# Will this change to a Trainium2 kernel pass its check?

The kernel runs 3 model parts in a row (tinyllama, hgrn, minicpm2) on the 8 cores of one Trainium2 chip. It is written with Tile and Bass and kept as a source tree under src/, which a build step joins into one file. The check builds it, runs it in the instruction-level simulator with the race detector on, and compares the outputs with a reference. The source before the change passes.

## The change

~~~diff
--- a/src/hgrn/plan.py
+++ b/src/hgrn/plan.py
@@ -15,7 +15,7 @@
     ("xg2_allT", 768, "upA", "tail"), ("xg2_allD", 3328, "qkv3", "proj3"),
     ("row4", 512, "gatesB", "proj3", 4), ("hid2", 1024, "gatesB", "up3", 4),
     ("part2", 4096, "tail", "up3", 3), ("part2T", 768, "tail", "up3"),
-    ("recv2A", 4096, "upA", "up3"), ("recv2T", 768, "upA", "qkv3"), ("recv2B", 4096, "qkv3", "up3"), ("recv2D", 3328, "qkv3", "up3"),
+    ("recv2A", 4096, "qkv3", "up3"), ("recv2T", 768, "upA", "qkv3"), ("recv2B", 4096, "qkv3", "up3"), ("recv2D", 3328, "qkv3", "up3"),
     ("y1", 1536, "proj2", "fin3"), ("x3", 100, "proj2", "up3"), ("x3_all", 832, "upA", "qkv3"),
 ]
 def rows_192(name):
--- a/src/minicpm2/plan.py
+++ b/src/minicpm2/plan.py
@@ -27,11 +27,11 @@
     w = ins["minicpm2_w_down"].rearrange("(k p) n -> p k n", p=120)
     return [(t[:, k, at : at + 512], w[:, k, at : at + 512]) for k in range(4) for at in range(0, 1536, 512)]
 LOADS = [
-    Load("k_past", "tail", "qkv3", _past("minicpm2_k_past")),
-    Load("wq3", "tail", "qkv3", by_ktiles(KT, 320, 4, lambda ins: [(at, ins["minicpm2_w_" + x]) for at, x in ((0, "q"), (192, "k"), (256, "v"))])),
+    Load("k_past", "gatesB", "tail", _past("minicpm2_k_past")),
+    Load("wq3", "gatesB", "qkv3", by_ktiles(KT, 320, 4, lambda ins: [(at, ins["minicpm2_w_" + x]) for at, x in ((0, "q"), (192, "k"), (256, "v"))])),
     Load("v_past", "tail", "mix", _past("minicpm2_v_past")),
     Load("wp3", "tail", "proj3", rows_192("minicpm2_w_o_own")),
-    Load("wgu3", "scores", "up3", by_ktiles(KT, 960, 1, lambda ins: [(0, ins["minicpm2_w_gate"]), (480, ins["minicpm2_w_up"])])),
+    Load("wgu3", "qkv3", "up3", by_ktiles(KT, 960, 1, lambda ins: [(0, ins["minicpm2_w_gate"]), (480, ins["minicpm2_w_up"])])),
     Load("wd3", "mix", "up3", [([120, 4, 1536], _down)]),
 ]
 EXCHANGES = {
--- a/src/schedule.py
+++ b/src/schedule.py
@@ -15,9 +15,9 @@
     ("mixA", "mixB", "xg1A", "xg1 sums A", "mixC", "xg1B", "xg1 sums B", "xg1C", "xg1 sums C"),
     (
         "part1A", "y0A", "y0 sums A", "part1B", "part1C", "y0B", "y0 sums B", "zA", "y0C", "y0 sums C", "zB", "xg2A",
-        "xg2 sums A", "zT", "xg2T", "xg2 sums T", "xg2B", "xg2 sums B", "zD", "part2A", "part2T", "x3",
+        "xg2 sums A", "zT", "xg2T", "xg2 sums T", "xg2B", "xg2 sums B", "zD", "part2T", "x3",
     ),
-    ("xg2D", "xg2 sums D", "part2B", "m", "x4", "part2D", "y2"),
+    ("xg2D", "xg2 sums D", "part2B", "m", "x4", "part2D", "part2A", "y2"),
 )
 UP, DOWN = (6, 0, 1, 2), (3, 4, 5)
 ORDERED = {getattr(mybir.EngineType, e) for e in ("PE", "Activation", "DVE", "Pool", "SP")}
@@ -35,8 +35,7 @@
         with tc.manual_schedule(engines=ORDERED):
             start(cx)
             tinyllama(cx)
-            hgrn(cx)
-            minicpm2(cx)
+            minicpm2(cx, hgrn(cx))
             cx.exchange.finish()
 def start(cx):
     consts.warm(cx)
@@ -84,15 +83,19 @@
     go(mlp1.down(cx, A, DOWN))
     some(scale, 1)
     up, summed = mlp1.up(cx, C, UP, scale), finish1.reduce(cx, A, 3)
-    for unit in range(3):
+    for piece in range(3):
         last = some(up, 1)
-        p2.finish_gates(cx, 2 * unit)
-        p2.finish_gates(cx, 2 * unit + 1)
+        p2.finish_gates(cx, piece)
     cx.stream.hold(last)
+    some(summed, 1)
+    p2.finish_gates(cx, 3)
     go(summed)
 def hgrn(cx):
     cx.stream.feed("wgu2_rest", "wd2")
-    go(mlp1.down(cx, B, DOWN), mlp1.down(cx, C, DOWN))
+    go(mlp1.down(cx, B, DOWN))
+    for piece in (4, 5):
+        p2.finish_gates(cx, piece)
+    go(mlp1.down(cx, C, DOWN))
     gated, summed = gates.run(cx, A, (6, 0, 1, 2, 4)), finish1.reduce(cx, B, 5)
     some(gated, 2)
     some(summed, 1)
@@ -100,7 +103,10 @@
     stored = finish1.store(cx, A, (3, 5))
     some(stored, 2)
     go(finish1.reduce(cx, C, 3))
-    go(gates.run(cx, B, (6, 0, 1, 2, 4)), scan.run(cx, B, [B]))
+    gated = gates.run(cx, B, (6, 0, 1, 2, 4))
+    cx.stream.hold(some(gated, 1))
+    cx.stream.feed("wq3", "k_past")
+    go(gated, scan.run(cx, B, [B]))
     a, sent, up = project2.run(cx, A, A, 3), scan.run(cx, C, [TAIL, BODY]), mlp2.up(cx, A, (3, 4), mlp2.row(cx, A))
     some(a, 2)
     gated = gates.run(cx, C, (5, 6, 0, 1, 2))
@@ -109,36 +115,44 @@
     some(sent, 1)
     qkv3.prepare(cx)
     go(stored, finish1.store(cx, B, (3, 5)))
-    stored = finish1.store(cx, C, (5, 6))
+    some(up, 2)
+    projected, turning = project2.run(cx, TAIL, C, 6), cache.turn(cx, (2, 5))
+    cx.stream.hold(some(projected, 1))
+    cx.stream.feed("v_past", "wp3")
+    go(projected, up, project2.run(cx, B, B, 5), sent)
+    few, scale = mlp2.few(cx, TAIL, (0, 1)), mlp2.row(cx, B)
+    some(few, 1)
+    some(turning, 2)
+    go(few)
+    some(scale, 1)
+    up, stored = mlp2.up(cx, B, (3, 4), scale), finish1.store(cx, C, (0, 1))
+    some(turning, 2)
     some(stored, 2)
     some(up, 2)
-    go(project2.run(cx, TAIL, C, 6), stored)
-    go(up, project2.run(cx, B, B, 5), sent, mlp2.down(cx, A, (2, 3, 4)))
-    few, scale, turning = mlp2.few(cx, TAIL, (0, 1)), mlp2.row(cx, B), cache.turn(cx, (0, 1, 2, 3))
-    cx.stream.hold(some(few, 1))
-    cx.stream.feed("wq3", "k_past", "v_past", "wp3")
-    go(few)
-    some(scale, 1)
-    go(mlp2.up(cx, B, (4, 5), scale), finish2.reduce(cx, TAIL, TAIL, 6), turning)
-def minicpm2(cx):
+    go(finish2.reduce(cx, TAIL, TAIL, 6), turning, stored)
+    return up
+def minicpm2(cx, b):
     asking, scored, mixed = qkv3.run(cx), scores.run(cx), mix.run(cx)
     cx.stream.hold(some(asking, 1))
+    cx.stream.feed("wgu3")
     go(project2.run(cx, BODY, C, 6), asking)
-    cx.stream.feed("wgu3")
     some(scored, 1)
-    go(mlp2.down(cx, B, (4, 5, 6)), scored)
+    go(b, scored)
     cx.stream.feed("wd3")
-    go(mixed)
+    go(mlp2.down(cx, B, (4, 5, 7)), mixed)
     scale = mlp2.row(cx, BODY)
     some(scale, 1)
     go(mlp2.up(cx, BODY, (2, 3), scale))
-    go(project3.run(cx), mlp2.down(cx, BODY, (4, 5, 6)))
-    go(finish2.reduce(cx, A, A, 1), finish2.reduce(cx, B, B, 2))
+    go(project3.run(cx), mlp2.down(cx, BODY, (4, 5, 6)), mlp2.down(cx, A, (4, 5, 6)))
     raised = mlp3.up(cx)
     some(raised, 12)
-    finish2.turn(cx, A, 1)
+    go(finish2.reduce(cx, B, B, 2))
     finish2.turn(cx, B, 3)
-    go(raised, mlp3.down(cx), finish2.reduce(cx, BODY, BODY, 2))
+    go(raised, mlp3.down(cx), finish2.reduce(cx, BODY, BODY, 2), finish2.reduce(cx, A, A, 1))
     finish2.turn(cx, C, 3)
-    go(finish3.run(cx))
+    finish2.turn(cx, A, 4)
+    last = finish3.run(cx)
+    some(last, 1)
+    matmul.keep_warm(cx, 10240, 5)
+    go(last)
 
--- a/src/tinyllama/plan.py
+++ b/src/tinyllama/plan.py
@@ -13,7 +13,7 @@
     ("row2", 512, "upA", "upC", 3), ("hid1A", 1536, "upA", "downA"), ("hid1B", 1536, "upB", "downB"), ("hid1C", 1536, "upC", "downB"),
     ("part1", 4096, "downA", "gatesB", 2), ("recv1A", 4096, "upA", "upC"), ("recv1B", 4096, "upA", "gatesA"), ("recv1C", 4096, "upA", "gatesA"),
     ("y0", 512, "upC", "qkv3", 3), ("y0_rows", 4096, "gatesA", "tail", 2),
-    ("y0_allA", 4096, "upA", "gatesA"), ("y0_allB", 4096, "upA", "proj2"), ("y0_allC", 4096, "upA", "proj2"),
+    ("y0_allA", 4096, "upA", "gatesA"), ("y0_allB", 4096, "upA", "proj2"), ("y0_allC", 4096, "upA", "tail"),
 ]
 def _p_major(name, chunk):
     def piece(k):
~~~

## Review

The change moves tile lifetimes in three plan.py files and reorders src/schedule.py. This look is to find out what src/schedule.py looks like before the change.

~~~text
$ cat -n src/schedule.py | sed -n '1,80p'
1	from concourse import bass, mybir
2	from src.common import arena, consts, matmul, vectors
3	from src.common.chunks import A, ALL, B, BODY, C, TAIL
4	from src.common.ctx import BF16, F32, Ctx
5	from src.common.exchange import Exchange
6	from src.common.stream import Stream
7	from src.common.weave import run as go, some
8	from src.tinyllama import plan as p1, inputs, qkv as qkv1, attention, project as project1, mlp as mlp1, finish as finish1
9	from src.hgrn import plan as p2, gates, scan, project as project2, mlp as mlp2, finish as finish2
10	from src.minicpm2 import plan as p3, cache, qkv as qkv3, scores, mix, project as project3, mlp as mlp3, finish as finish3
11	LOADS = vectors.LOADS + p1.LOADS + p2.LOADS + p3.LOADS
12	BUFFERS = consts.BUFFERS + p1.BUFFERS + p2.BUFFERS + p3.BUFFERS + [b for load in LOADS for b in load.buffers()]
13	EXCHANGES = p1.EXCHANGES | p2.EXCHANGES | p3.EXCHANGES
14	GROUPS = (
15	    ("mixA", "mixB", "xg1A", "xg1 sums A", "mixC", "xg1B", "xg1 sums B", "xg1C", "xg1 sums C"),
16	    (
17	        "part1A", "y0A", "y0 sums A", "part1B", "part1C", "y0B", "y0 sums B", "zA", "y0C", "y0 sums C", "zB", "xg2A",
18	        "xg2 sums A", "zT", "xg2T", "xg2 sums T", "xg2B", "xg2 sums B", "zD", "part2A", "part2T", "x3",
19	    ),
20	    ("xg2D", "xg2 sums D", "part2B", "m", "x4", "part2D", "y2"),
21	)
22	UP, DOWN = (6, 0, 1, 2), (3, 4, 5)
23	ORDERED = {getattr(mybir.EngineType, e) for e in ("PE", "Activation", "DVE", "Pool", "SP")}
24	def run(tc, ins, outs):
25	    places = arena.solve(BUFFERS)
26	    with tc.tile_pool(name="arena", bufs=1) as sbuf, tc.psum_pool(name="banks", bufs=1) as psum:
27	        cx = Ctx(tc, dict(ins), outs, sbuf, psum, places)
28	        owned = bass.ds((cx.pid % 6) * 256, 256)
29	        for name in ("hgrn_w_o", "minicpm2_w_o"):
30	            cx.ins[name + "_own"] = cx.ins[name][:, owned]
31	        for name in vectors.OWNED:
32	            cx.ins[name + "_own"] = cx.ins[name][owned]
33	        cx.ins["tinyllama_x_own"] = cx.ins["tinyllama_x"][:, bass.ds(cx.pid * 256, 256)]
34	        cx.stream = Stream(cx, LOADS)
35	        with tc.manual_schedule(engines=ORDERED):
36	            start(cx)
37	            tinyllama(cx)
38	            hgrn(cx)
39	            minicpm2(cx)
40	            cx.exchange.finish()
41	def start(cx):
42	    consts.warm(cx)
43	    consts.identity(cx, "ident", BF16)
44	    consts.identity(cx, "ident32", F32)
45	    inputs.load(cx)
46	    cx.stream.feed("vec_rows", "wo1")
47	    cx.stream.feed("wgu1", count=4)
48	    cx.stream.feed("x_own", "own_rows", "bias_o")
49	    cx.stream.feed("wgu1", count=3)
50	    cx.stream.depth = 3
51	    cx.exchange = Exchange(cx, [[(name, EXCHANGES[name]) for name in group] for group in GROUPS])
52	def tinyllama(cx):
53	    consts.build(cx)
54	    qkv1.prepare(cx)
55	    matmul.keep_warm(cx, 7168, 4)
56	    woven = attention.run(cx)
57	    some(woven, 1)
58	    vectors.turn(cx)
59	    gates.prepare(cx)
60	    a, b, c = (project1.run(cx, chunk, n) for n, chunk in enumerate(ALL))
61	    cx.stream.hold(some(a, 1))
62	    cx.stream.feed("wgu1", count=2)
63	    go(a, woven)
64	    some(b, 3)
65	    up, scale = mlp1.up_by_rows(cx, A, (3, 4, 5)), mlp1.row(cx, A)
66	    cx.stream.hold(some(up, 1))
67	    cx.stream.feed("wgu1", "wd1", "wg2", "wp2")
68	    go(b)
69	    some(up, 6)
70	    some(scale, 1)
71	    some(up, 3)
72	    go(scale)
73	    scale = mlp1.row(cx, B)
74	    some(up, 2)
75	    some(scale, 1)
76	    some(up, 2)
77	    go(scale, up)
78	    up, scale = mlp1.up(cx, B, UP), mlp1.row(cx, C)
79	    some(up, 1)
80	    some(c, 3)
~~~

Those lines showed three exchange groups, an arena solver that takes BUFFERS, a Stream with hold and feed, and weave helpers. This look is to find out how arena.solve turns the first and last names in a buffer entry into byte offsets, and what orders the reuse of those bytes.

~~~text
$ cat -n src/common/arena.py | sed -n '1,80p'
1	import random
2	from src.common.timeline import STAGE
3	LIMIT = 207 * 1024
4	ALIGN = 32
5	TRIES = 4000
6	def solve(buffers):
7	    rows = []
8	    for name, size, first, last, *slots in buffers:
9	        step, slots = -(-size // ALIGN) * ALIGN, slots[0] if slots else 1
10	        rows.append((step * slots, name, STAGE[first], STAGE[last], step, slots))
11	    assert len({r[1] for r in rows}) == len(rows), "two buffers share a name"
12	    tops = []
13	    for seed in range(TRIES):
14	        shuffle = random.Random(seed)
15	        weight = {r[1]: r[0] * (r[3] - r[2] + 2) * shuffle.uniform(0.4, 1.0) for r in rows}
16	        places, top = _place(sorted(rows, key=lambda r: (-weight[r[1]], r[1])))
17	        if top <= LIMIT:
18	            return places
19	        tops.append(top)
20	    raise AssertionError(f"no room: {min(tops)}; needed by stage {_needed(rows)}")
21	def _place(rows):
22	    placed, places = [], {}
23	    for total, name, first, last, step, slots in rows:
24	        at = 0
25	        for low, high in sorted((o, o + t) for o, t, f, l in placed if f <= last and first <= l):
26	            if at + total <= low:
27	                break
28	            at = max(at, high)
29	        placed.append((at, total, first, last))
30	        places[name] = (at, step, slots)
31	    return places, max(o + t for o, t, _, _ in placed)
32	def _needed(rows):
33	    return {stage: sum(r[0] for r in rows if r[2] <= n <= r[3]) for stage, n in STAGE.items()}
~~~

Arena lines 21 to 31 place buffers so that entries with overlapping stage ranges get separate bytes; what orders reuse is not in those lines. This look is to find out how src/common/exchange.py allocates receive tiles and signals other cores.

~~~text
$ cat -n src/common/exchange.py | sed -n '1,80p'
1	from concourse import mybir
2	from concourse.replica_groups import get_cc_xor_peer_info
3	from src.common.ctx import F32
4	GROUPS = [list(range(8))]
5	ARMS = 256
6	FROM_ALL = "recv3"
7	SLOTS = 64
8	LOOSE = 6
9	ROWS = "R p f -> S p R f"
10	class Exchange:
11	    def __init__(self, cx, groups):
12	        self.cx, self.groups, self.at, self.todo, self.unread = cx, groups, -1, [], {}
13	        self._open_next()
14	    def _open_next(self):
15	        self.at += 1
16	        if self.at == len(self.groups):
17	            return
18	        cx, group = self.cx, self.groups[self.at]
19	        self.todo = [name for name, _ in group]
20	        self._settle()
21	        landing = [self._landing(*tile) for _, tiles in group for tile in tiles]
22	        slots = SLOTS if self.at == 0 else 2 * len(group)
23	        self.opening = cx.tc.collective(replica_groups=GROUPS, shared_outs=landing, sems=slots, stream=f"group{self.at % 2}")
24	        self.cc = self.opening.__enter__()
25	        self.free = list(self.cc.sems)
26	    def _landing(self, buffer, chunk, shape, dtype):
27	        tile = self.cx.tile(buffer, shape, dtype, chunk)
28	        if buffer == FROM_ALL:
29	            self.cx.nc.gpsimd.memset(tile[:], 0.0)
30	        return tile[:]
31	    def _sent(self, name):
32	        assert self.todo.pop(0) == name, name
33	        if not self.todo:
34	            self.opening.__exit__(None, None, None)
35	            self._open_next()
36	    def _settle(self, loose=LOOSE):
37	        self.free_sources(*list(self.unread)[: max(len(self.unread) - loose, 0)])
38	    def free_sources(self, *names):
39	        for name in names:
40	            if name in self.unread:
41	                cc, slot, count, sources = self.unread.pop(name)
42	                cc.wait_inc(slot, count, acquire_for_writing=sources, block_collective=True)
43	    def finish(self):
44	        self._settle(0)
45	    def hold(self, instruction):
46	        cx = self.cx
47	        gate = cx.nc.gpsimd.memset(cx.tile("tiny", [1, 1], F32)[:], 0.0)
48	        how = mybir.DependencyInfo(mybir.DependencyClass.Sync, mybir.DependencyReason.DATA)
49	        cx.tc.add_manual_dep(gate.ins, instruction.ins.name, how, reason="one exchange after the other")
50	    def send(self, name, parts, form="repeat"):
51	        assert self.todo[0] == name, (self.todo, name)
52	        self._settle()
53	        cc, arrived, read = self.cc, self.free.pop(), self.free.pop()
54	        total = 0
55	        for dst, src, pattern in parts:
56	            total += cc.remote_dma_broadcast_einops(dst, src, remote_sem=arrived, local_sem=read, **{form: pattern})
57	        cc.wait_inc(arrived, total, acquire=[dst for dst, _, _ in parts])
58	        count = len(parts) * self.cx.nc.gpsimd.remote_dma_broadcast_local_sem_inc
59	        self.unread[name] = (cc, read, count, [src for _, src, _ in parts])
60	        self._sent(name)
61	    def send_192(self, name, full, half, sent_full, sent_half):
62	        self.send(name, [(full, sent_full, ROWS), (half[0:64, 1:9], sent_half, ROWS), (half[64:128, 0:8], sent_half, ROWS)])
63	    def send_words(self, name, dst, src):
64	        self.send(name, [(dst[:].bitcast(F32), src[:].bitcast(F32), ROWS)])
65	    def send_to_rank0(self, name, parts):
66	        assert self.todo[0] == name, (self.todo, name)
67	        cx, cc, arrived = self.cx, self.cc, [self.free.pop() for _ in parts]
68	        for arm in cx.tc.SwitchCoreId([mybir.EngineType.Pool], n=ARMS):
69	            rank = arm.logical % 8
70	            peer = _route(arm, rank, 0)
71	            for (dst, slot, src), slots in zip(parts, arrived):
72	                for to, what in zip(slot(rank), src):
73	                    cc.remote_dma(to, what, remote_sem=slots, pid=peer.peer_pid, routing_id=peer.peer_routing_id, dma_engine_mask=peer.peer_dma_mask)
74	            if rank == 0:
75	                for (dst, slot, src), slots in zip(parts, arrived):
76	                    engines = len(src) * sum(bin(_route(arm, r, 0).peer_dma_mask).count("1") for r in range(8))
77	                    cc.wait_inc(slots, engines, acquire=[dst])
78	        self._sent(name)
79	def _route(arm, sender, receiver):
80	    return get_cc_xor_peer_info(arm.logical - arm.logical % 8 + sender, sender ^ receiver, node_id_4=arm.node_id_4)
~~~

exchange.py opens the next group inside the last send of a group. This look is to find out what stage order src/common/timeline.py, from which arena.py takes STAGE, holds for names like gatesB, tail, qkv3 and up3.

~~~text
$ cat -n src/common/timeline.py | sed -n '1,30p'
1	NAMES = (
2	    "in", "attn",
3	    "proj",
4	    "upA", "upB", "downA", "upC",
5	    "downB",
6	    "gatesA",
7	    "gatesB",
8	    "proj2",
9	    "tail",
10	    "qkv3", "scores", "mix", "proj3",
11	    "up3", "fin3",
12	)
13	STAGE = {name: n for n, name in enumerate(NAMES)}
14	FIRST, LAST = NAMES[0], NAMES[-1]
~~~

timeline.py lists 18 stages with tail before qkv3. The hazards are group 3 landings over tiles ending at tail, and part2A order. This look is to find out how src/common/weave.py interleaves the steps.

~~~text
$ cat -n src/common/weave.py | sed -n '1,50p'
1	def run(*stages):
2	    for stage in stages:
3	        for _ in stage:
4	            pass
5	def some(stage, units):
6	    out = None
7	    for _ in range(units):
8	        out = next(stage, None)
9	    return out
~~~

exchange.py lines 31 to 35 open group 3 when x3 is sent, and the change ends k_past and y0_allC at tail while cache.turn and finish1.store C run beside finish2.reduce of TAIL. This look is to find out at which yield src/hgrn/finish.py sends x3 and how many yields the reduce has.

~~~text
$ cat -n src/hgrn/finish.py | sed -n '1,60p'
1	from src.common import norm, residual, transpose
2	from src.common.chunks import TAIL, within
3	from src.common.ctx import ACT, BF16, F32
4	def reduce(cx, part, whole, bank):
5	    y = cx.live.get("y1") or cx.tile("y1", [128, 2, 384], BF16)
6	    old = cx["xn2" + whole.name][:, :, within(part, whole)]
7	    residual.reduce_received(cx, cx["recv2" + part.name], old, y[:, :, part.lo : part.lo + part.n], (bank,))
8	    if part is TAIL:
9	        _send_tail(cx, y[:, :, part.lo : part.lo + part.n])
10	    yield
11	def _send_tail(cx, y):
12	    nc = cx.nc
13	    x3, sq = cx["x3"], cx.tile("sq", [128, 2, 24], BF16)
14	    nc.vector.tensor_copy(x3[:, 0:48].rearrange("p (m t) -> p m t", m=2), y)
15	    nc.scalar.activation(out=sq[:], in_=y, func=ACT.Square)
16	    norm.square_sums(cx, sq[:], x3[0:24, 48:50].bitcast(F32), (7,))
17	    cx.exchange.send_words("x3", cx["x3_all"], x3)
18	def turn(cx, chunk, bank):
19	    nc, ps = cx.nc, cx.bank([128, 256], BF16, (bank,))
20	    own = cx.live.get("y1_own") or cx.tile("y1_own", [128, 3, 256], BF16)
21	    for m in range(2):
22	        transpose.to_bank(cx, ps, [(m * 128, cx["y1"][:, m, chunk.lo : chunk.lo + 128])])
23	    nc.scalar.copy(own[:, chunk.lo // 128, :], ps[:])
~~~

The change moves k_past to gatesB through tail. This look is to find out how src/minicpm2/cache.py reads k_past and how many yields its turn has.

~~~text
$ cat -n src/minicpm2/cache.py | sed -n '1,60p'
1	from src.common import transpose
2	from src.common.ctx import BF16
3	from src.minicpm2.config import BLOCKS, PAIRS
4	from src.minicpm2.plan import past
5	def turn(cx, ring):
6	    nc = cx.nc
7	    kT = cx.tile("kT3", [128, PAIRS, 642], BF16)
8	    for j in range(PAIRS):
9	        ps = cx.bank([128, BLOCKS * 128], BF16, ring)
10	        for two in range(2):
11	            blocks = [(k * 128, past(cx, "k_past", 2 * j + two, k)) for k in range(BLOCKS)]
12	            transpose.to_bank(cx, ps, blocks, at=two * 64)
13	        (nc.scalar.copy if j % 2 else nc.vector.tensor_copy)(kT[:, j, 0:640], ps[:])
14	        yield
~~~

The change extends y0_allC to tail and runs finish1.store of C with banks (0, 1) at a new place. This look is to find out how src/tinyllama/finish.py reads y0_allC and how many yields store has.

~~~text
$ cat -n src/tinyllama/finish.py | sed -n '1,70p'
1	from concourse import mybir
2	from src.common import residual, transpose
3	from src.common.ctx import ACT, BF16
4	def reduce(cx, chunk, bank):
5	    nc, n = cx.nc, chunk.n
6	    y = cx.tile("y0", [128, 2, n], BF16, chunk.name)
7	    residual.reduce_received(cx, cx["recv1" + chunk.name], cx["xn1" + chunk.name][:], y[:], (bank,))
8	    residual.gather(cx, chunk, y, "y0")
9	    sq = cx.tile("sq", [128, 2, n], BF16, "y0" + chunk.name)
10	    nc.scalar.activation(out=sq[:], in_=y[:], func=ACT.Square)
11	    yield
12	    residual.send_sums(cx, chunk, "y0")
13	    yield
14	def store(cx, chunk, ring):
15	    nc, every = cx.nc, cx["y0_all" + chunk.name]
16	    rows = cx.tile("y0_rows", [128, 2, 8, 128], BF16)
17	    for half, copy in enumerate((nc.vector.tensor_copy, nc.scalar.copy)):
18	        ps = cx.bank([128, 8, 128], BF16, ring)
19	        for i in range(8):
20	            transpose.to_bank(cx, ps[:, i, :], [(0, every[:, 4 * half + i // 2, (i % 2) * 128 : (i % 2) * 128 + 128])])
21	        copy(rows[:, half], ps[:])
22	        yield
23	    for arm in cx.tc.SwitchCoreId([mybir.EngineType.SP], n=128):
24	        if arm.logical % 8 == 0:
25	            nc.sync.dma_start(out=cx.outs[0][chunk.lo : chunk.lo + 128], in_=rows[:].rearrange("p h i c -> p (h i c)"))
26	    yield
~~~

weave.run drains its steps one after the other, so the new final go sends x3 and opens group 3 before the rest of turning and before the third yield of store, whose SP copy reads y0_rows ending at tail. cache.py line 8 loops PAIRS times, and the new schedule advances turning by two units twice before x3 is sent. This look is to find out the values of PAIRS and BLOCKS and everything in src/minicpm2 that uses them.

~~~text
$ grep -rnE 'PAIRS|BLOCKS|k_past' src
src/minicpm2/mix.py:3:from src.minicpm2.config import BLOCKS, ROWS, SEQS
src/minicpm2/mix.py:7:    ps = cx.bank([128, BLOCKS, ROWS], BF16, (0,))
src/minicpm2/mix.py:8:    for k in range(BLOCKS):
src/minicpm2/mix.py:14:    pT, p_new = cx.tile("pT3", [128, BLOCKS, ROWS], BF16), cx["p_new"]
src/minicpm2/mix.py:21:        for k in range(BLOCKS + 1):
src/minicpm2/mix.py:24:                weights, values = (pT[:, k], past(cx, "v_past", b, k)) if k < BLOCKS else (p_new, new_v[:])
src/minicpm2/mix.py:25:                nc.tensor.matmul(out[32 * i : 32 * i + 3, q, :], lhsT=weights[:, 3 * b : 3 * b + 3], rhs=values, start=k == 0, stop=k == BLOCKS)
src/minicpm2/config.py:4:KT, OWNERS, PAIRS, BLOCKS = 12, 6, 12, 5
src/minicpm2/config.py:11:    "minicpm2_k_past": (None, EIGHT, None, None),
src/minicpm2/plan.py:4:from src.minicpm2.config import BLOCKS, KT, PAIRS, SEQS
src/minicpm2/plan.py:6:    ("kT3", PAIRS * 642 * 2, "tail", "scores"),
src/minicpm2/plan.py:21:            return [(t[:], ins[name].rearrange("b h (p k) e -> p (b h) (k e)", k=BLOCKS)[:, b : b + STEP])]
src/minicpm2/plan.py:22:        return [128, STEP, BLOCKS * 64], fill
src/minicpm2/plan.py:30:    Load("k_past", "tail", "qkv3", _past("minicpm2_k_past")),
src/minicpm2/cache.py:3:from src.minicpm2.config import BLOCKS, PAIRS
src/minicpm2/cache.py:7:    kT = cx.tile("kT3", [128, PAIRS, 642], BF16)
src/minicpm2/cache.py:8:    for j in range(PAIRS):
src/minicpm2/cache.py:9:        ps = cx.bank([128, BLOCKS * 128], BF16, ring)
src/minicpm2/cache.py:11:            blocks = [(k * 128, past(cx, "k_past", 2 * j + two, k)) for k in range(BLOCKS)]
src/minicpm2/scores.py:3:from src.minicpm2.config import PAIRS, ROWS
src/minicpm2/scores.py:8:        for j in range(PAIRS):
src/minicpm2/scores.py:9:            nc.tensor.matmul(ps[:, lo:hi], lhsT=qz[:, 72 * j : 72 * j + 72], rhs=kT[:, j, lo:hi], start=j == 0, stop=j == PAIRS - 1)
src/schedule.py:119:    cx.stream.feed("wq3", "k_past", "v_past", "wp3")
src/tinyllama/attention.py:7:PAIRS = HEADS // 2
src/tinyllama/attention.py:88:        self.banks = [cx.bank([128, 2, 512], F32, (2 * pair,)) for pair in range(PAIRS)]
src/tinyllama/attention.py:113:        self.mixed = self.mixed or cx.bank([128, PAIRS, 128], F32, (MIXED[t],))
src/tinyllama/attention.py:120:        mixT = cx.tile("mixT", [128, PAIRS, 128], BF16)
~~~

Sends must come in group order, as exchange.py line 32 asserts, and the change moves part2A behind part2D. This look is to find out every send call in src/.

~~~text
$ grep -rnE 'exchange\.|send_sums|def gather|residual\.' src
src/minicpm2/mix.py:39:    cx.exchange.send_192("m", cx["m_full"], cx["m_half"], mA[:], mB[:])
src/minicpm2/project.py:20:    cx.exchange.send_words("x4", cx["x4_all"], x4)
src/minicpm2/finish.py:10:    cx.exchange.send_to_rank0("y2", [last, before])
src/schedule.py:40:            cx.exchange.finish()
src/common/norm.py:35:def gathered_row(cx, sums, dim, name, ring, chunk, on_pool=True):
src/common/residual.py:16:def gather(cx, chunk, sent, name):
src/common/residual.py:18:    cx.exchange.send(name + chunk.name, [(every[:], sent[:].rearrange("p m t -> p (m t)"), ROWS)])
src/common/residual.py:19:def send_sums(cx, chunk, name):
src/common/residual.py:26:    cx.exchange.send(f"{name} sums {chunk.name}", [(cx["sums_all" + name + chunk.name][:], sums[:], "R p f -> S (R p) f")])
src/tinyllama/mlp.py:52:        cx.exchange.free_sources("part1A")
src/tinyllama/mlp.py:60:    cx.exchange.send("part1" + chunk.name, [(recv[:], part[:].rearrange("p s m t -> p s (m t)"), "R p S f -> S p R f")], form="rearrange")
src/tinyllama/project.py:15:    residual.gather(cx, chunk, sent, "xg1")
src/tinyllama/project.py:17:    residual.send_sums(cx, chunk, "xg1")
src/tinyllama/project.py:21:    sent = residual.with_gain(cx, chunk, ps[:], gain, name)
src/tinyllama/finish.py:7:    residual.reduce_received(cx, cx["recv1" + chunk.name], cx["xn1" + chunk.name][:], y[:], (bank,))
src/tinyllama/finish.py:8:    residual.gather(cx, chunk, y, "y0")
src/tinyllama/finish.py:12:    residual.send_sums(cx, chunk, "y0")
src/tinyllama/attention.py:122:        cx.exchange.send("mix" + chunk.name, [(cx["mix_all" + chunk.name][:], mixT[:].rearrange("p m t -> p (m t)"), ROWS)])
src/hgrn/mlp.py:36:    cx.exchange.send("part2" + part.name, [(recv[:], out[:].rearrange("p s m t -> p s (m t)"), "R p S f -> S p R f")], form="rearrange")
src/hgrn/project.py:15:    residual.gather(cx, chunk, kept(cx, chunk, ps, "hgrn_g_m", "xg2", "xn2"), "xg2")
src/hgrn/project.py:17:    residual.send_sums(cx, chunk, "xg2")
src/hgrn/finish.py:7:    residual.reduce_received(cx, cx["recv2" + part.name], old, y[:, :, part.lo : part.lo + part.n], (bank,))
src/hgrn/finish.py:17:    cx.exchange.send_words("x3", cx["x3_all"], x3)
src/hgrn/scan.py:18:        cx.exchange.send_192("z" + name, cx["z_full" + name], cx["z_half" + name], *(z[:, tokens] for z in sent))
~~~

config.py line 4 gives PAIRS 12, so eight of twelve turning units read k_past after x3 opens group 3. A tile at a reused offset is the point on which the k_past and y0_rows hazards turn. This look is to find out which docs lines describe offset tiles, overlap and release.

~~~text
$ grep -rnE 'overlap|offset=|[Rr]eleas|older tile|last (use|read|access)' docs
(library or docs, not printed)
~~~

The docs search pointed to docs/trainium-docs/programming-models/02-tile.md lines 29 to 56 on tile offsets. This look is to find out what the offsets section says about reading an older tile after an overlapping newer tile is written.

~~~text
$ cat -n docs/trainium-docs/programming-models/02-tile.md | sed -n '44,82p'
(library or docs, not printed)
~~~

02-tile.md line 48 showed that, for tiles placed by offset, the first write is held until tiles written before it on the same bytes are no longer used; line 63 gives a deadlock where a tile written ahead of a block, If or loop is used in it and another tile on the same bytes is written in it. Open are the exact arena offsets and how the scheduler places the SP switch against the Pool opening.

## Verdict

1. The change moves part2A to group 3, ends k_past at tail, shifts the stages of recv2A and y0_allC, and moves orders and rings.
2. Send order (exchange.py 32): weave.py runs steps one after another, so zD, part2T, x3, then xg2D, sums D, part2B, m, x4, part2D, part2A, y2 match the groups. Group 3 has 16 slots for seven pairs and two.
3. Heaviest risk: x3 opens group 3 (exchange.py 33 to 35) while eight of twelve turning units still read k_past, which ends at tail, and the SP copy still reads y0_rows. Before, k_past lasted to qkv3 and the copy was written earlier. By 02-tile.md line 48 the first write of a tile placed by offset is held until tiles written before it on the same bytes are no longer used. The Pool opening likely stalls only; cache.py 8 to 14 has no Pool step. The deadlock of line 63 concerns a tile written ahead of a block, If or loop and used in it, with another tile on the same bytes written in it. The switch's placement stays open.
4. y0_allC is read by both halves of store before x3 is sent.
5. Arena fit and the first yields of gates and project2 were not read; they are likely harmless.

Forecast: passes.

## The check

~~~text
tile_stack_tinyllama_hgrn_minicpm2.py: 42 modules, 1585 lines
Relative error of output 0 in the simulator: 5.338e-03
Relative error of output 1 in the simulator: 7.073e-03
Relative error of output 2 in the simulator: 7.207e-03
1 passed
~~~

## What the pass rests on

The check passed, with errors of at most 7.207e-03 over three outputs, and it does not show why. The part2 ring of three slots now serves B, D and A while their sends stay unsettled late. This look is to find out why src/tinyllama/mlp.py line 52 frees part1A by name with two part1 slots.

~~~text
$ cat -n src/tinyllama/mlp.py | sed -n '40,62p'
40	    for i in (0, 2, 4):
41	        ps = cx.bank([128, 2, 2, n], F32, ring)
42	        for j in range(2):
43	            for side, at in _tiles(i + j):
44	                last = matmul.accumulate(cx, [(ps[:, j, side], lambda k, at=at: cx.stream.ktile(W, k)[:, at : at + 128])], ktiles)
45	        for _ in scale:
46	            pass
47	        _gated(cx, i, ps, cx["row2" + chunk.name], hid)
48	        yield last
49	def down(cx, chunk, ring):
50	    hid, n = cx["hid1" + chunk.name], chunk.n
51	    if chunk is C:
52	        cx.exchange.free_sources("part1A")
53	    part = cx.tile("part1", [128, 8, 2, n], BF16)
54	    def weights(s, m, k):
55	        at = s * 256 + m * 128
56	        return cx.stream.ktile("wd1", k)[:, at : at + 128]
57	    used = [hid, *cx.stream.arrived["wd1"]]
58	    pipeline.sums(cx, "down1", [128, 2, n], ring, 8, [(k, hid[:, k, :]) for k in range(6)], weights, used, (part, lambda s: part[:, s]))
59	    recv = cx["recv1" + chunk.name]
60	    cx.exchange.send("part1" + chunk.name, [(recv[:], part[:].rearrange("p s m t -> p s (m t)"), "R p S f -> S p R f")], form="rearrange")
61	    yield
~~~

exchange.py line 42 settles sources by a wait_inc with acquire_for_writing and block_collective. This look is to find out where lib/concourse/tile.py describes acquire_for_writing and local_sem, in order to learn what holds a sent tile until that wait.

~~~text
$ grep -rnE 'acquire_for_writing|block_collective|local_sem' lib/concourse/tile.py
(library or docs, not printed)
~~~

tinyllama/mlp.py takes the third part1 tile only after part1A is freed, as there are two part1 slots, and the search pointed to lib/concourse/tile.py 629 to 655 and 733 to 806. This look is to find out whether a local_sem source keeps its tile until the wait_inc that names it.

~~~text
$ cat -n lib/concourse/tile.py | sed -n '734,808p'
(library or docs, not printed)
~~~

The search also pointed to lib/concourse/tile.py 629 to 655, the class text on local_sem and acquire_for_writing. This look is to find out what that text says happens to a source that is overwritten before its slot has been waited for.

~~~text
$ cat -n lib/concourse/tile.py | sed -n '622,665p'
(library or docs, not printed)
~~~

The class text at tile.py 632 to 655 showed that Tile does not track a local_sem send's end, so the wait_inc naming the source announces it. When part2A's tile is taken, x3, xg2D, sums D, part2B, m, x4 and part2D are unsettled. Does the kernel still build with two part2 slots?

src/hgrn/plan.py gives part2 three slots, one each for B, D and A in the new order. With two, the part2A tile takes the slot of part2B. The memset at src/hgrn/mlp.py line 25, on Pool, needs that slot, but the wait_inc that settles part2B comes later on Pool, in Exchange.finish, since _settle leaves up to six older sends unsettled. Pool keeps the written order, so the memset and that wait should block each other and the build should stop in the scheduler with a deadlock on a tile slot.

~~~diff
--- a/src/hgrn/plan.py
+++ b/src/hgrn/plan.py
@@ -14,7 +14,7 @@
     ("xn2", 1024, "gatesA", "up3", 4), ("xg2", 512, "gatesA", "mix", 4), ("xg2_allA", 4096, "upA", "tail"), ("xg2_allB", 4096, "upA", "scores"),
     ("xg2_allT", 768, "upA", "tail"), ("xg2_allD", 3328, "qkv3", "proj3"),
     ("row4", 512, "gatesB", "proj3", 4), ("hid2", 1024, "gatesB", "up3", 4),
-    ("part2", 4096, "tail", "up3", 3), ("part2T", 768, "tail", "up3"),
+    ("part2", 4096, "tail", "up3", 2), ("part2T", 768, "tail", "up3"),
     ("recv2A", 4096, "qkv3", "up3"), ("recv2T", 768, "upA", "qkv3"), ("recv2B", 4096, "qkv3", "up3"), ("recv2D", 3328, "qkv3", "up3"),
     ("y1", 1536, "proj2", "fin3"), ("x3", 100, "proj2", "up3"), ("x3_all", 832, "upA", "qkv3"),
 ]
~~~

Deadlock at the build: Tile's scheduler likely reports the Pool memset of the third part2 tile waiting for the slot that the late wait_inc for part2B holds. The simulator likely never runs.

~~~text
tile_stack_tinyllama_hgrn_minicpm2.py: 42 modules, 1585 lines
E   concourse.bass_interp.DeadlockException: Deadlock detected!
E   Tile part22_4447 (needed by I-4448, InstMemset from src/hgrn/mlp.py:25) is waiting for a slot of tag 'offset=21568 bytes=4096 bufs=1 align_bytes=32' of pool 'arena' (bufs=1); all of that tag's slots are held by part20_3957.
E   If the tiles on a line above must be live at the same time, raise bufs= for their tag or give some of them another tag.
E   If tiles on the same bytes must be live at the same time, give one of them other bytes, for example with offset= or a larger ring window.
Core 0 deadlocked waiting for tile slot part22_4447 (space=SB, bytes=524288, tag=Some("offset=21568 bytes=4096 bufs=1 align_bytes=32_arena_95")) in I-4448
(cores stuck: [0]; every core's waits and its program are in check.log)
1 failed
~~~

## Why

The changed kernel passed with three part2 slots in src/hgrn/plan.py, one each for the tiles of mlp2.down for B, BODY and A, in that order. With two slots the build stopped in Tile's scheduler: the memset at src/hgrn/mlp.py line 25 needed part22, whose slot part20 held. In src/common/exchange.py _settle leaves up to six older sends unsettled, so the wait_inc for part2B is written after that memset, in Exchange.finish; the printed message does not name that wait. The runs do not isolate what keeps the k_past and y0_rows reads written after group 3 opens safe, nor whether those tiles share bytes with its landings. With a slot for each of the three part2 tiles the kernel passed, and in the changed order two slots left the third tile waiting for the first.

Read before the verdict: src/schedule.py:1-80, src/common/arena.py:1-80, src/common/exchange.py:1-80, src/common/timeline.py:1-30, src/common/weave.py:1-50, src/hgrn/finish.py:1-60, src/minicpm2/cache.py:1-60, src/tinyllama/finish.py:1-70, docs/trainium-docs/programming-models/02-tile.md:44-82.
